# Will this change to a Trainium2 kernel pass its check?

The kernel runs 3 model parts in a row (bertb, ebf, cerebras) on the 8 cores of one Trainium2 chip. It is written with Tile and Bass and kept as a source tree under src/, which a build step joins into one file. The check builds it, runs it in the instruction-level simulator with the race detector on, and compares the outputs with a reference. The source before the change passes.

## The change

~~~diff
--- a/src/schedule.py
+++ b/src/schedule.py
@@ -68,6 +68,8 @@
     n = mix.send_segs(k, n)
     n = mix.send_rest(k, n)
     padded = n.pool
+    probe(k, "mix0a")
+    probe(k, "mix0c")
     n = ffn.zero_rows(k, n)
     load.late_sync(k)
     ebf_load.rows(k, n.pool)
@@ -128,6 +130,7 @@
     exchange.close(k, n, k.s.done[0])
     return n
 def cerebras(k, n, pid):
+    probe(k, "hand")
     n = cer_load.masks(k, n)
     cer_load.residual(k, pid)
     n = cer_project.emit(k, n)
@@ -135,6 +138,8 @@
     n = cer_out.emit(k, n)
     n = cer_mlp.emit(k, n)
     exchange.collect(k, "out1", ebf_output.SENDS, k.s.done[1], k.dram["y1"])
+    probe(k, "sum2a")
+    probe(k, "sum2b")
     for i in range(2):
         n = cer_mlp.total(k, n, i)
         cer_output.send(k, n, i)
@@ -144,4 +149,8 @@
     with tc.If(pid == 0):
         for out, src in pairs:
             nc.sync.dma_start(out=out, in_=src)
+def probe(k, sem):
+    for c in range(2, 17, 2):
+        k.nc.gpsimd.wait_ge(k.s.rx[sem], c)
+        k.nc.gpsimd.nop()
 
~~~

## Review

The diff adds a function probe to src/schedule.py that waits on k.s.rx semaphores for counts 2 to 16 on gpsimd, and calls it at mix0a, mix0c, hand, sum2a and sum2b. What stands around the mix0a and mix0c calls in src/schedule.py, and which sends come before and after them?

~~~text
$ cat -n src/schedule.py | sed -n '1,80p'
1	from contextlib import ExitStack
2	from src.bertb import attend_order, ffn, load, mix, norms, output, project
3	from src.bertb import plan as bertb_plan
4	from src.cerebras import attend as cer_attend
5	from src.cerebras import fold
6	from src.cerebras import load as cer_load
7	from src.cerebras import mlp as cer_mlp
8	from src.cerebras import out as cer_out
9	from src.cerebras import output as cer_output
10	from src.cerebras import plan as cer_plan
11	from src.cerebras import project as cer_project
12	from src.common import arena as A
13	from src.common import consts, exchange, sems, stream, vec
14	from src.common.kernel import Kernel
15	from src.common.types import BF16, Counts
16	from src.ebf import attend as ebf_attend
17	from src.ebf import gate, hand, merge, mlp, norm_in, taps
18	from src.ebf import load as ebf_load
19	from src.ebf import output as ebf_output
20	from src.ebf import plan as ebf_plan
21	from src.ebf import project as ebf_project
22	def run(tc, ins, outs):
23	    nc = tc.nc
24	    with ExitStack() as stack:
25	        arena = A.Arena(nc, stack)
26	        t = consts.tensors(arena) | bertb_plan.tensors(arena) | ebf_plan.tensors(arena)
27	        early, late = t | cer_plan.early(arena), cer_plan.tensors(arena)
28	        t = early | late
29	        shapes = {"y0": [1280, 768], "y1": [768, 768], "y1_all": [256, 768], "xpad": [264, 768], "pbpad": [12, ebf_plan.PB]}
30	        dram = {name: nc.dram_tensor(f"{name}_rows", shape, BF16) for name, shape in shapes.items()}
31	        k = Kernel(nc, sems.alloc(tc), t, {}, arena, ins, dram)
32	        d0, d1 = k.s.done
33	        first = [x[:] for x in early.values()] + [arena.psum[:]] + [dram[x][:] for x in ("y1", "y1_all", "xpad", "pbpad")]
34	        with tc.tile_critical(name="bertb_ebf", done={(d0, 1): [dram["y0"][:]], (d0, 2): first}):
35	            first_loads(k)
36	            pid = nc.sync.partition_id()
37	            k.u.update(stream.place(arena, bertb_plan.units(ins) + ebf_plan.units(ins, dram["pbpad"], pid) + cer_plan.units(ins, pid)))
38	            first += [u.tensor[:] for u in k.u.values()]
39	            n = bertb(k, pid)
40	            n = ebf(k, n, pid)
41	        store(nc, tc, pid, [(outs[0][:, :], dram["y0"][:, :])])
42	        last = [x[:] for name, x in late.items() if name != "y2_all0"] + [t[name][:] for name in cer_plan.FROM_BEFORE]
43	        last += [u.tensor[:] for u in k.u.values() if u.name.startswith("cerebras")] + [arena.psum[:], dram["y1_all"][:]]
44	        with tc.tile_critical(name="cerebras", done={(d1, 1): [dram["y1"][:]], (d1, 2): [t["y2_all0"][:]], (d1, 3): last}):
45	            cerebras(k, n, pid)
46	        pairs = [(outs[2][128 * i : 128 * i + 128, :], t[f"y2_all{i}"][:]) for i in range(2)]
47	        store(nc, tc, pid, [(outs[1][:, :], dram["y1"][:, :])] + pairs)
48	def first_loads(k):
49	    consts.load_id(k.nc, k.s, k.t)
50	    load.first(k)
51	def bertb(k, pid):
52	    nc, s, t = k.nc, k.s, k.t
53	    n = consts.emit(nc, s, Counts(), k.arena, t)
54	    early = [u for u in k.u.values() if not u.after]
55	    stream.load(nc, s, early[:6])
56	    load.rows_sync(k)
57	    load.own_sync(k, pid)
58	    vec.load(nc, s, k.ins, t["vec_rows"])
59	    cer_load.columns(k, pid)
60	    load.own_last(k, pid)
61	    stream.load(nc, s, early[6:])
62	    ebf_load.position_bias(k)
63	    n = project.frames(k, n)
64	    n = project.emit(k, n)
65	    n = project.half_of_b(k, n)
66	    n = attend_order.emit(k, n)
67	    n = ffn.pads(k, n)
68	    n = mix.send_segs(k, n)
69	    n = mix.send_rest(k, n)
70	    padded = n.pool
71	    n = ffn.zero_rows(k, n)
72	    load.late_sync(k)
73	    ebf_load.rows(k, n.pool)
74	    ffn.residual(k)
75	    n = vec.transpose(nc, s, n, k.arena, t["vec_rows"], t["ident"], t["vec"], 4)
76	    n = ffn.project(k, n, padded)
77	    stream.load(nc, s, [u for u in k.u.values() if 0 < u.after <= ebf_plan.PE_PROJECT])
78	    projected = n.pe
79	    n = norms.norm_a(k, n)
80	    exchange.grant(k, "kv_free", pe=projected)
~~~

Lines 67 to 79 show mix.send_segs and mix.send_rest directly before the mix0a and mix0c probes; those lines do not show where hand and out1 stand. What do the remaining lines of src/schedule.py show around the hand probe and the two sum2 probes?

~~~text
$ cat -n src/schedule.py | sed -n '80,150p'
80	    exchange.grant(k, "kv_free", pe=projected)
81	    normed = n.dve
82	    n = taps.gate(k, n)
83	    n = taps.merge(k, n)
84	    before_up = n
85	    ffn.up(k, n, normed)
86	    n = ffn.down(k, before_up)
87	    n = norms.norm_m1(k, n, bertb_plan.PE_DOWN + 1)
88	    return taps.select(k, n)
89	def ebf(k, n, pid):
90	    n = norm_in.emit(k, n)
91	    n = ebf_project.keys_values(k, n)
92	    ebf_project.send(k, n)
93	    n = taps.prob_rows(k, n)
94	    n = norms.norm_m0(k, n, bertb_plan.PE_END)
95	    exchange.grant(k, "hand_free", dve=n.dve)
96	    n = gate.up(k, n)
97	    n = ebf_project.queries(k, n)
98	    queries = n
99	    n = gate.scale(k, n)
100	    ebf_attend.begin(k, queries._replace(pe=n.pe))
101	    n = gate.gains(k, n)
102	    n = taps.late_pads(k, n)
103	    n = ebf_attend.emit(k, n)
104	    output.send(k, n)
105	    n = cer_load.zero(k, n)
106	    cer_load.rows(k, n, pid)
107	    stream.load(k.nc, k.s, [u for u in k.u.values() if u.after > ebf_plan.PE_PROJECT])
108	    n = merge.project(k, n)
109	    n = merge.emit(k, n)
110	    n = fold.bias_column(k, n)
111	    column = n.dve
112	    n = mlp.norm_m(k, n)
113	    normed = n.dve
114	    n = fold.keys_queries(k, n, column, 3)
115	    n = mlp.turn(k, n, normed)
116	    before_up = n
117	    mlp.up(k, n, n.dve)
118	    n = fold.weights(k, n, "kq", ebf_plan.PE_NORM_M + 1)
119	    n = mlp.down(k, before_up._replace(dve=n.dve))
120	    n = hand.norm_rows(k, n)
121	    normed = n.dve
122	    n = fold.values(k, n, 1)
123	    n = hand.send(k, n, normed)
124	    n = fold.weights(k, n, "v", ebf_plan.PE_HAND + 1)
125	    exchange.grant(k, "cer_free", dve=n.dve)
126	    ebf_output.send(k, n)
127	    exchange.collect(k, "out0", output.SENDS, k.s.done[0], k.dram["y0"])
128	    exchange.close(k, n, k.s.done[0])
129	    return n
130	def cerebras(k, n, pid):
131	    n = cer_load.masks(k, n)
132	    cer_load.residual(k, pid)
133	    n = cer_project.emit(k, n)
134	    n = cer_attend.emit(k, n)
135	    n = cer_out.emit(k, n)
136	    n = cer_mlp.emit(k, n)
137	    exchange.collect(k, "out1", ebf_output.SENDS, k.s.done[1], k.dram["y1"])
138	    for i in range(2):
139	        n = cer_mlp.total(k, n, i)
140	        cer_output.send(k, n, i)
141	        exchange.collect(k, "out2" + "ab"[i], 1, k.s.done[1], k.t[f"y2_all{i}"])
142	    exchange.leave(k, 15, output.SENDS + ebf_output.SENDS + 2)
143	def store(nc, tc, pid, pairs):
144	    with tc.If(pid == 0):
145	        for out, src in pairs:
146	            nc.sync.dma_start(out=out, in_=src)
~~~

The probes wait on k.s.rx[sem] at counts up to 16. Which lines in src/ define rx and use or clear its entries, and where do the names mix0a, mix0c, hand, sum2a and sum2b appear?

~~~text
$ grep -rnE '\brx\b|mix0|"hand|sum2|"mix|sem_clear|\.clear\(|rx\[' src
src/ebf/hand.py:25:    nc.vector.tensor_copy(t["hand_own"][:].rearrange("p c q -> p (c q)"), k.arena.bank16(0, 128, 6 * m)).then_inc(s.dve, 1)
src/ebf/hand.py:26:    exchange.granted(k, "hand_free")
src/ebf/hand.py:28:    to, mine = t["hand_all"][:].rearrange("p r c q -> p r (c q)"), t["hand_own"][:].rearrange("p c q -> p (c q)")
src/ebf/hand.py:29:    exchange.gather(k, to, mine, "hand", "R p f -> S p R f")
src/ebf/merge.py:14:        op = nc.tensor.transpose(k.arena.bank16(c // 3, 128, LOC, LOC * (c % 3)), t["mixn"][0:LOC, 128 * c : 128 * c + 128], t["ident"][0:LOC, 0:LOC])
src/ebf/merge.py:17:    flat = lambda b: t["mixT1"][:, 3 * b : 3 * b + 3, :].rearrange("p c q -> p (c q)")
src/ebf/merge.py:30:        accumulate(nc, ps, [(weights(c), near(t["mixT1"][:, c, :])) for c in range(6)], after=free).then_inc(s.pe, 1)
src/ebf/plan.py:28:            ("mixn", [128, D], BF16, 4608),
src/ebf/plan.py:29:            ("mixT1", [128, 6, LOC], BF16, 6144),
src/ebf/plan.py:56:            ("hand_all", [128, 8, 6, 32], BF16, 62720),
src/ebf/plan.py:61:            ("hand_own", [128, 6, 32], BF16, 58496),
src/ebf/attend.py:22:        nc.tensor.wait_ge(s.rx[f"key{h // 6}"], 16)
src/ebf/attend.py:59:        nc.tensor.wait_ge(s.rx[f"val{h // 6}"], 16)
src/ebf/attend.py:102:    nc.vector.tensor_tensor(t["mixn"][0:LOC, :].rearrange("p (h e) -> p h e", h=HEADS), mix, each, ALU.mult).then_inc(s.dve, 1)
src/schedule.py:95:    exchange.grant(k, "hand_free", dve=n.dve)
src/common/exchange.py:5:    k.nc.gpsimd.remote_dma_broadcast_einops(out, in_, remote_sem=k.s.rx[sem], local_sem=k.s.tx, rearrange=pattern)
src/common/exchange.py:7:    k.nc.gpsimd.remote_dma_broadcast_einops(out, in_, remote_sem=k.s.rx[sem], local_sem=k.s.tx, repeat=pattern, sizes=sizes or None)
src/common/exchange.py:13:    k.nc.gpsimd.remote_sem_update_broadcast(remote_sem=k.s.rx[sem], local_sem=k.s.granted)
src/common/exchange.py:15:    k.nc.gpsimd.wait_ge(k.s.rx[sem], ARRIVED)
src/common/exchange.py:24:                out_ap=out, in_ap=in_, remote_sem=k.s.rx[sem], local_sem=k.s.sent, pid=to.pnc, routing_id=to.rid, dma_engine_mask=mask
src/common/exchange.py:31:            k.nc.gpsimd.wait_ge(k.s.rx[sem], count * sum(engines(r) for r in range(N_CORE)))
src/common/sems.py:11:    rx: dict
src/common/sems.py:17:RX = ("mix0a", "mix0b", "mix0c", "key0", "key1", "val0", "val1", "hand", "seg2", "mix2a", "mix2b", "row2a", "row2b", "sum2a", "sum2b", "out0", "out1", "out2a", "out2b", "kv_free", "hand_free", "cer_free")
src/common/sems.py:29:        rx={k: new(f"rx_{k}") for k in RX},
src/cerebras/mlp.py:19:    nc.vector.wait_ge(s.rx["row2" + "ab"[i]], 16)
src/cerebras/mlp.py:79:    exchange.scatter(k, t["sum_all"][:, :, i, :], t["part"][:, i, :], "sum2" + "ab"[i], "R p (S c) -> S p R c")
src/cerebras/mlp.py:99:    nc.tensor.wait_ge(s.rx["sum2" + "ab"[i]], 16)
src/cerebras/project.py:9:        pairs = [(w[:, c, 128 * a : 128 * a + 128], k.t["hand_all"][:, :, c, :]) for c in range(6)]
src/cerebras/project.py:18:    nc.tensor.wait_ge(s.rx["hand"], 16)
src/cerebras/project.py:20:    nc.vector.wait_ge(s.rx["hand"], 16)
src/cerebras/project.py:22:    nc.vector.tensor_copy(dst, t["hand_all"][:].rearrange("p r c q -> p c r q")).then_inc(s.dve, 1)
src/cerebras/plan.py:14:FROM_BEFORE = ("ident", "ones", "vec", "par", "stat", "hand_all", "rows2", "bqk2")
src/cerebras/plan.py:37:            ("mix_own", [128, 384], BF16, 17312),
src/cerebras/plan.py:41:            ("mix_all", [128, 8, 384], BF16, 19712),
src/cerebras/attend.py:35:        nc.vector.tensor_copy(t["mix_own"][:, 128 * u : 128 * u + 128], k.arena.bank(u, 128, 128)).then_inc(s.dve, 1)
src/cerebras/attend.py:37:    for part, sem, dve in ((slice(0, 256), "mix2a", 11), (slice(256, 384), "mix2b", 12)):
src/cerebras/attend.py:39:        exchange.gather(k, t["mix_all"][:, :, part], t["mix_own"][:, part], sem, "R p f -> S p R f")
src/cerebras/load.py:37:    k.nc.sync.wait_ge(k.s.rx["seg2"], 16)
src/cerebras/out.py:16:        nc.tensor.wait_ge(s.rx["mix2a" if i == 0 else "mix2b"], 16)
src/cerebras/out.py:17:        heads = [(t["mix_all"][:, 2 * j + i, 128:256], w.tensor[:, 3 * j + 1, :]) for j in range(4)]
(51 lines in all)
~~~

The grep placed rx use at src/common/exchange.py lines 5, 7, 13, 15, 24 and 31, and 'hand' goes out by exchange.gather before the probe. What do the gather, scatter, grant, collect and close functions wait on?

~~~text
$ cat -n src/common/exchange.py | sed -n '1,60p'
1	from concourse import replica_groups as groups
2	N_CORE = 8
3	ARRIVED = 16
4	def scatter(k, out, in_, sem, pattern):
5	    k.nc.gpsimd.remote_dma_broadcast_einops(out, in_, remote_sem=k.s.rx[sem], local_sem=k.s.tx, rearrange=pattern)
6	def gather(k, out, in_, sem, pattern, **sizes):
7	    k.nc.gpsimd.remote_dma_broadcast_einops(out, in_, remote_sem=k.s.rx[sem], local_sem=k.s.tx, repeat=pattern, sizes=sizes or None)
8	def grant(k, sem, pe=0, dve=0):
9	    if pe:
10	        k.nc.gpsimd.wait_ge(k.s.pe, pe)
11	    if dve:
12	        k.nc.gpsimd.wait_ge(k.s.dve, dve)
13	    k.nc.gpsimd.remote_sem_update_broadcast(remote_sem=k.s.rx[sem], local_sem=k.s.granted)
14	def granted(k, sem):
15	    k.nc.gpsimd.wait_ge(k.s.rx[sem], ARRIVED)
16	def arms(k):
17	    for arm in k.nc.gpsimd.switch_core_id(n=128):
18	        rank = arm.logical % N_CORE
19	        phys = groups.logical_to_physical_core_id(arm.logical - rank)
20	        to = type(arm.pa).from_phys(phys)
21	        mask = groups.get_dma_mask_from_physical(arm.pa.phys, phys)
22	        def send(out, in_, sem):
23	            k.nc.gpsimd.remote_dma(
24	                out_ap=out, in_ap=in_, remote_sem=k.s.rx[sem], local_sem=k.s.sent, pid=to.pnc, routing_id=to.rid, dma_engine_mask=mask
25	            )
26	        yield rank, send
27	def collect(k, sem, count, done, buffer):
28	    k.nc.gpsimd.clobber_nop([k.nc.gpsimd.lower_ap(buffer[:])])
29	    for arm in k.nc.gpsimd.switch_core_id(n=128):
30	        if arm.logical % N_CORE == 0:
31	            k.nc.gpsimd.wait_ge(k.s.rx[sem], count * sum(engines(r) for r in range(N_CORE)))
32	    k.nc.gpsimd.nop().then_inc(done, 1)
33	def close(k, n, done):
34	    for sem, count in ((k.s.pe, n.pe), (k.s.act, n.act), (k.s.dve, n.dve)):
35	        k.nc.gpsimd.wait_ge(sem, count)
36	    k.nc.gpsimd.nop().then_inc(done, 1)
37	def leave(k, broadcasts, sends):
38	    for arm in k.nc.gpsimd.switch_core_id(n=128):
39	        k.nc.gpsimd.wait_ge(k.s.sent, engines(arm.logical % N_CORE) * sends)
40	    k.nc.gpsimd.wait_ge(k.s.tx, ARRIVED * broadcasts)
41	    k.nc.gpsimd.wait_ge(k.s.granted, ARRIVED * 3)
42	def engines(rank):
43	    return 16 if rank < 4 else 8
~~~

The probed mix0a and mix0c semaphores are filled by mix.send_segs or mix.send_rest, or both, which src/schedule.py calls just before. Which lines of src/bertb/mix.py send on them, and what gpsimd waits stand around them?

~~~text
$ grep -rnE . src/bertb/mix.py
1:from src.bertb.config import LOC, SEG0
2:from src.bertb.project import windows
3:from src.common import exchange
4:def send_segs(k, n):
5:    nc, s, t = k.nc, k.s, k.t
6:    nc.gpsimd.wait_ge(s.att["mv"], 2)
7:    nc.gpsimd.wait_ge(s.pool, n.pool)
8:    segs = windows(t["mixa"], SEG0 - 4, 40).rearrange("p (g r) q -> p g r q", g=3)
9:    nc.gpsimd.tensor_copy(t["send"][0:64, :, 64:].rearrange("p r (g q) -> p g r q", g=3), segs).then_inc(s.pool, 1)
10:    nc.gpsimd.wait_ge(s.att["mv"], 3)
11:    nc.gpsimd.wait_ge(s.pool, n.pool + 1)
12:    scatter(k, slice(0, 128), slice(64, LOC), "mix0a")
13:    return n._replace(pool=n.pool + 1)
14:def send_rest(k, n):
15:    nc, s, t = k.nc, k.s, k.t
16:    nc.gpsimd.wait_ge(s.att["mv"], 4)
17:    nc.gpsimd.tensor_copy(t["send"][0:64, :, 0:64], t["mixa"][:, 0:SEG0].rearrange("p (r q) -> p r q", r=8)).then_inc(s.pool, 1)
18:    nc.gpsimd.wait_ge(s.pool, n.pool + 1)
19:    scatter(k, slice(0, 64), slice(0, 64), "mix0b")
20:    nc.gpsimd.wait_ge(s.att["mv"], 5)
21:    scatter(k, slice(64, 128), slice(0, 64), "mix0c")
22:    return n._replace(pool=n.pool + 1)
23:def scatter(k, rows, cols, sem):
24:    exchange.scatter(k, k.t["recv"][rows, :, cols], k.t["send"][rows, :, cols], sem, "R p S f -> S p R f")
~~~

Lines 10 to 13 and 18 to 22 of src/bertb/mix.py show each core sending before the probe, while src/common/exchange.py line 15 waits for 16. The hazards are different senders meeting counts 2 to 14, and gpsimd stalling others. Where do the docs describe semaphore races and partial waits?

~~~text
$ grep -rnE '[Ss]emaphore.*(race|ambig|order)|race.*semaphore|wait.*(intermediate|ambig|partial)|different increment|remote_sem' docs
(library or docs, not printed)
~~~

Which files and lines in lib/concourse define remote_dma_broadcast_einops, its increment of the remote semaphore, and the detector's rule for a wait that several increments can meet?

~~~text
$ grep -rnE 'def remote_dma_broadcast|[Ss]emaphore race|sem.*race|race.*sem|remote_sem.*(inc|add|2)|ambiguous' lib/concourse
(library or docs, not printed)
~~~

The grep pointed to lib/concourse/bass.py line 811 for the broadcast's definition. What does that definition say about the increment per sender and about waiting for less than the full count?

~~~text
$ cat -n lib/concourse/bass.py | sed -n '811,885p'
(library or docs, not printed)
~~~

The earlier library grep did not show the detector's rule for a wait that several unordered increments can meet. Which lines in lib/concourse hold error classes or messages on semaphore conflicts and unordered increments before a wait?

~~~text
$ grep -rnE '[Ss]emaphore\w*(Race|Conflict)|SemRace|class \w*Race|could (also )?(be )?(meet|satisf)|unordered incre|partial (count|wait)|which increment|increments? .*(wait|unordered)' lib/concourse
(library or docs, not printed)
~~~

The definition passes the semaphores on and states no increment per sender. The search pointed to lib/concourse/race_detector.pyi, which holds the exception SemaphoreRace at line 42. What rule does that stub state for a wait that several unordered increments can meet, such as counts 2 to 14 here?

~~~text
$ cat -n lib/concourse/race_detector.pyi | sed -n '38,117p'
(library or docs, not printed)
~~~

The stub names SemaphoreRace without a rule. Line 720 of ring_allgather_16_cores.py, found earlier, speaks of a threshold met by a mix of engines. Do the lines of docs/ that name SemaphoreRace, thresholds, a less-than-full count or the race detector state whether an intermediate wait is refused?

~~~text
$ grep -rnE 'SemaphoreRace|[Rr]ace detector.*(wait|semaphore|count)|(wait|semaphore|count).*[Rr]ace detector|threshold.*(mix|sem|wait)|(full|intermediate|partial) count|some of (the|its) increments' docs
(library or docs, not printed)
~~~

Those docs lines state no refusal of intermediate waits. An earlier search pointed to lib/concourse/kernels/custom_comms/integration.py line 438, on the detector rejecting a signal. Under what condition are increments from other cores rejected against a wait? Whether the sum2 scatter at src/cerebras/mlp.py line 79 precedes the probes remains open.

~~~text
$ cat -n lib/concourse/kernels/custom_comms/integration.py | sed -n '405,465p'
(library or docs, not printed)
~~~

The lines of integration.py speak of a group barrier's own semaphores and the next signal on them after a round; they do not state the rule for intermediate counts. Open remain the exact detector rule and the position of the sum2 scatters. Is the change rejected as a semaphore race?

## Verdict

1. The change adds gpsimd waits at 2, 4, up to 16 on rx mix0a, mix0c, hand, sum2a and sum2b, each followed by a nop. It moves no memory and adds no increment.
2. Before, the waits on hand (src/cerebras/project.py lines 18 and 20) and on sum2 (src/cerebras/mlp.py line 99) that were read ask for 16. Such a wait needs the whole total if eight senders likely add 2 each; no read line gives the share of one sender.
3. Engine order: src/bertb/mix.py lines 12, 19 and 21 issue the mix0 sends before the first probe, and src/ebf/hand.py line 29 issues hand before its probe. Those three semaphores show no cycle of waits. For sum2, the scatter at src/cerebras/mlp.py line 79 was not placed in a function, so a deadlock there stays open, weighed as less likely.
4. Memory: the probes access no tile, so the read lines show no new overlap.
5. Heaviest risk: a wait at 2 to 14 can likely be met by the increments of whichever cores come first, and nothing orders the increments of different cores against each other or against that wait. The later ones can land before or after it. src/common/exchange.py lines 5 and 7 put all senders on one semaphore.
6. The integration.py lines concern a group barrier's own semaphores. They do not settle intermediate counts, so this hazard is open and likely fires at the mix0a probe.

Forecast: semaphore race.

## The check

~~~text
tile_stack_bertb_ebf_cerebras.py: 49 modules, 2204 lines
E   concourse.bass_interp.WorkerRaceCondition: Worker process crashed during simulation: 1 (exit code 1), 2 (exit code 1), 3 (exit code 1), 4 (exit code 1), 5 (exit code 1), 6 (exit code 1), 7 (exit code 1), 8 (exit code 1)
E   Worker 1 raised bass_rust.SemaphoreRace: core 7 (I-1185) increments semaphore 145:rx_mix0a from 2 to 4 and is ordered neither after Pool (I-1216)'s wait for it >= 2 nor after core 0 (I-1185) (incremented it to 2), which that wait counted: on hardware it may land first and be what that wait saw instead.
E   (The other workers' errors are in this exception's `raised`, and on stderr.)
1 failed
~~~

## Finding the cause

The check answered that the wait for 2 on rx_mix0a is a SemaphoreRace: cores 0 and 7 each add 2 and nothing orders them. A gpsimd wait for the complete count needs each core's own send ahead of it on gpsimd. Where in src/cerebras/mlp.py do the sum2 scatters at line 79 stand against total and the waits?

~~~text
$ cat -n src/cerebras/mlp.py | sed -n '50,115p'
50	        stream.arrived(nc.tensor, s, k.u[f"cerebras_up{b}"])
51	    rows = slice(128 * i, 128 * i + 128)
52	    for h in range(6):
53	        w = lambda c: k.u[f"cerebras_up{c // 6}"].tensor[:, c % 6, 128 * h : 128 * h + 128]
54	        pairs, free = [(w(c), t["h4T"][:, c, rows]) for c in range(12)], (s.act, act + h - 2) if h >= 3 else None
55	        hidden.chunk(k, k.arena.bank(UP[h % 3], 128, 128), pairs, free, pe + h + 1, t["hid4T"][:, h, rows], ACT.Gelu_apprx_tanh, bias[h])
56	def down(k, n, i):
57	    nc, s, t = k.nc, k.s, k.t
58	    pe, act, dve = n.pe + PE["down"][i], n.act + ACT_AT["down"][i], n.dve + DVE["down"][i]
59	    nc.tensor.wait_ge(s.act, n.act + ACT_AT["up"][i] + 6)
60	    for b in range(2):
61	        stream.arrived(nc.tensor, s, k.u[f"cerebras_down{b}"])
62	    hid = lambda h: t["hid4T"][:, h, 128 * i : 128 * i + 128]
63	    for j in range(4):
64	        if j == 3:
65	            nc.tensor.wait_ge(s.dve, dve + 1)
66	        elif j == 0 and i:
67	            nc.tensor.wait_ge(s.dve, dve)
68	        w, ps = k.u[f"cerebras_down{j // 2}"].tensor, k.arena.bank(DOWN[j], 128, 384)
69	        accumulate(nc, ps, [(hid(h), w[:, h, 384 * (j % 2) : 384 * (j % 2) + 384]) for h in range(6)]).then_inc(s.pe, 1)
70	        dst = t["part"][:, i, 384 * j : 384 * j + 384]
71	        if j % 2:
72	            nc.scalar.wait_ge(s.pe, pe + j + 1)
73	            nc.scalar.copy(dst, ps).then_inc(s.act, 1)
74	        else:
75	            nc.vector.wait_ge(s.pe, pe + j + 1)
76	            nc.vector.tensor_copy(dst, ps).then_inc(s.dve, 1)
77	    nc.gpsimd.wait_ge(s.dve, dve + 2)
78	    nc.gpsimd.wait_ge(s.act, act + 2)
79	    exchange.scatter(k, t["sum_all"][:, :, i, :], t["part"][:, i, :], "sum2" + "ab"[i], "R p (S c) -> S p R c")
80	def emit(k, n):
81	    normed(k, n, 0)
82	    warm(k, 1, 10)
83	    turn(k, n, 0)
84	    normed(k, n, 1)
85	    up(k, n, 0)
86	    turn(k, n, 1)
87	    down(k, n, 0)
88	    up(k, n, 1)
89	    down(k, n, 1)
90	    return n._replace(pe=n.pe + END["pe"], act=n.act + END["act"], dve=n.dve + END["dve"], pool=n.pool + END["pool"])
91	def total(k, n, i):
92	    nc, s, t = k.nc, k.s, k.t
93	    ps = k.arena.bank(6 + i, 128, COLS)
94	    nc.tensor.wait_ge(s.dve, n.dve)
95	    nc.tensor.wait_ge(s.act, n.act)
96	    bias = (t["ones"][:, 0:128], t["rows2"][:, B_DOWN : B_DOWN + COLS])
97	    accumulate(nc, ps, [(t["ident"][:], t["row_own"][:, i, 0:COLS]), bias], stop=False)
98	    warm(k, 1, 2)
99	    nc.tensor.wait_ge(s.rx["sum2" + "ab"[i]], 16)
100	    accumulate(nc, ps, [(t["ident"][:], t["sum_all"][:, r, i, :]) for r in range(8)], start=False).then_inc(s.pe, 1)
101	    nc.vector.wait_ge(s.pe, n.pe + 1)
102	    nc.vector.tensor_copy(t["y2"][0:64, i, :], ps[0:64]).then_inc(s.dve, 1)
103	    nc.scalar.wait_ge(s.pe, n.pe + 1)
104	    nc.scalar.copy(t["y2"][64:128, i, :], ps[64:128]).then_inc(s.act, 1)
105	    return n._replace(pe=n.pe + 1, dve=n.dve + 1, act=n.act + 1)
~~~

For the hand probe, do the lines of src/ebf/hand.py show that its broadcast runs once per core, and that granted is passed before it?

~~~text
$ cat -n src/ebf/hand.py | sed -n '15,32p'
15	    return n._replace(dve=n.dve + 4, pool=n.pool + 2)
16	def send(k, n, dve):
17	    nc, s, t = k.nc, k.s, k.t
18	    m = 32
19	    nc.tensor.wait_ge(s.dve, dve)
20	    for c in range(6):
21	        op = nc.tensor.transpose(k.arena.bank16(0, 128, m, m * c), t["xhat3"][:, 128 * c : 128 * c + 128], t["ident"][0:m, 0:m])
22	    op.then_inc(s.pe, 1)
23	    warm(k, 2, 7)
24	    nc.vector.wait_ge(s.pe, n.pe + 1)
25	    nc.vector.tensor_copy(t["hand_own"][:].rearrange("p c q -> p (c q)"), k.arena.bank16(0, 128, 6 * m)).then_inc(s.dve, 1)
26	    exchange.granted(k, "hand_free")
27	    nc.gpsimd.wait_ge(s.dve, n.dve + 1)
28	    to, mine = t["hand_all"][:].rearrange("p r c q -> p r (c q)"), t["hand_own"][:].rearrange("p c q -> p (c q)")
29	    exchange.gather(k, to, mine, "hand", "R p f -> S p R f")
30	    return n._replace(dve=n.dve + 1, pe=n.pe + 1)
~~~

Lines 79 and 87 to 89 of src/cerebras/mlp.py put both sum2 scatters into emit, ahead of the probes, and src/ebf/hand.py line 29 broadcasts hand once, behind exchange.granted at line 26. This answers the deadlock question for sends on gpsimd. Does one wait for the complete 16 cure the race?

The message names Pool instruction I-1216, the wait for rx_mix0a >= 2. Core 0's increment had raised the semaphore to 2, and core 7's increment raised it to 4 with no order after that wait or after core 0's increment. Eight cores scatter to one semaphore through src/bertb/mix.py line 12 and src/common/exchange.py line 5, and the message shows steps of 2, so eight senders times 2 make 16, the ARRIVED of src/common/exchange.py line 3. A wait below 16 can be met before all eight senders are counted, by those that happen to come first. The added loop in probe, for c in range(2, 17, 2), sets this off at its first pass. The same loop serves mix0c, hand, sum2a and sum2b. Only at 16 are all increments counted.

~~~diff
--- a/src/schedule.py
+++ b/src/schedule.py
@@ -150,7 +150,6 @@
         for out, src in pairs:
             nc.sync.dma_start(out=out, in_=src)
 def probe(k, sem):
-    for c in range(2, 17, 2):
-        k.nc.gpsimd.wait_ge(k.s.rx[sem], c)
-        k.nc.gpsimd.nop()
+    exchange.granted(k, sem)
+    k.nc.gpsimd.nop()
 
~~~

The check likely passes: each probe waits once for 16, when all eight senders are counted, and each core's own sends on the probed semaphores precede its probe on gpsimd, so no SemaphoreRace and no deadlock is expected.

~~~text
tile_stack_bertb_ebf_cerebras.py: 49 modules, 2203 lines
Relative error of output 0 in the simulator: 3.541e-03
Relative error of output 1 in the simulator: 5.658e-03
Relative error of output 2 in the simulator: 6.468e-03
1 passed
~~~

## Why

The loop in probe, added to src/schedule.py, first made gpsimd wait for 2 on rx_mix0a, the semaphore that src/bertb/mix.py line 12 sends on. The check raised SemaphoreRace: core 0's increment had taken the count to 2 and core 7's took it to 4, ordered neither after the wait for 2 nor after core 0's increment, so it might land first and be what the wait saw. With one wait for 16 through exchange.granted in place of the loop, the check passed. That patch altered all five probes at once, so the runs isolate nothing on mix0c, hand, sum2a or sum2b. To carry away: on rx_mix0a, raised by unordered increments from several cores, a gpsimd wait for 2 failed, and the version whose probe waited for 16, ARRIVED in src/common/exchange.py, passed.

Read before the verdict: src/schedule.py:1-80, src/schedule.py:80-150, src/common/exchange.py:1-60, lib/concourse/bass.py:811-885, lib/concourse/race_detector.pyi:38-117, lib/concourse/kernels/custom_comms/integration.py:405-465.
